# Will this change to a Trainium2 kernel pass its check?

The kernel runs 3 model parts in a row (ditl, santa, persimmon) on the 8 cores of one Trainium2 chip. It is written with Tile and Bass and kept as a source tree under src/, which a build step joins into one file. The check builds it, runs it in the instruction-level simulator with the race detector on, and compares the outputs with a reference. The source before the change passes.

## The change

~~~diff
--- a/src/persimmon/layer.py
+++ b/src/persimmon/layer.py
@@ -58,8 +58,15 @@
             values.sums(env, m, s, spread.pop())
     return step
 def collect(env):
-    m, steps = env.persimmon, (values.groups, values.mixes, lambda *args: None)
-    return lambda s, t: steps[t](env, m, s)
+    m = env.persimmon
+    def step(s, t):
+        if t in (0, 0.5, 1):
+            values.part(env, m, s, int(2 * t))
+        if t == 1:
+            values.weighted(env, m, s)
+        if t == 1.5:
+            values.mixes(env, m, s)
+    return step
 def mix(env, cc, slot):
     exchange.gather(cc, slot, env.persimmon.mixes[:], env.persimmon.mix[:], "R p k t -> S p R k t")
 def output(env, slot):
--- a/src/persimmon/values.py
+++ b/src/persimmon/values.py
@@ -2,7 +2,7 @@
 def sums(env, m, s, ready):
     nc, c, a = env.nc, env.consts, env.arena
     nc.tensor.wait_ge(s.dve.sem, ready)
-    ps, turned = a.bank(0), a.bank(2).bitcast(BF16)[0:64, 0:192]
+    ps, turned = a.bank(2), a.bank(3).bitcast(BF16)[0:64, 0:192]
     for h in range(4):
         nc.tensor.transpose(turned[:, 48 * h : 48 * h + 48], m.v[:, h, :], c.ident[0:48, 0:48])
     for i in range(9):
@@ -17,7 +17,7 @@
     by_pair = lambda ap: ap.rearrange("p (b h) -> p b h", h=4)
     s.dve.up(nc.vector.tensor_tensor(out=by_pair(m.vp[:]), in0=by_head(turned), in1=by_pair(m.vp[:]), op=MUL))
     s.free(s.pe, m.v, m.px, c.ident, c.ones)
-    s.free(s.dve, m.rec, m.vp, *a.banks(0, 2))
+    s.free(s.dve, m.rec, m.vp, *a.banks(2))
 def part(env, m, s, j):
     nc, o, v = env.nc, env.arena.bank(1), env.stream.get(f"c_v{j}")
     for g in range(8 * j, 8 * j + 8):
@@ -26,10 +26,8 @@
             last = nc.tensor.matmul(o[:, 16 * g : 16 * g + 16], v[:, g % 8, i * 128 : (i + 1) * 128], rhs, start=i == 0, stop=i == 3)
     s.pe.up(last)
     s.free(s.pe, v, m.px, env.arena.psum[1])
-def groups(env, m, s):
+def weighted(env, m, s):
     nc, o = env.nc, env.arena.bank(1)
-    for j in range(3):
-        part(env, m, s, j)
     nc.vector.wait_ge(s.pe.sem, s.pe.n)
     for rows in (slice(0, 64), slice(64, 128)):
         src = o[rows, 0:384].rearrange("p (g k n) -> p g k n", k=2, n=8)[:, :, rows.start // 64, :]
@@ -39,7 +37,7 @@
     s.free(s.dve, m.rec, m.vp, m.u, *env.arena.banks(0))
     m.mixed = s.dve.n
 def mixes(env, m, s):
-    nc, c, out = env.nc, env.consts, env.arena.bank(3)[:, 0:96]
+    nc, c, out = env.nc, env.consts, env.arena.bank(0)[:, 0:96]
     nc.tensor.wait_ge(s.dve.sem, m.mixed)
     for pair in range(2):
         for h in range(2):
@@ -48,5 +46,5 @@
     nc.scalar.wait_ge(s.pe.sem, s.pe.up(last))
     s.act.up(nc.scalar.copy(m.mix[:].rearrange("p r b -> p (r b)"), out))
     s.free(s.pe, m.u, c.stack)
-    s.free(s.act, m.mix, *env.arena.banks(2))
+    s.free(s.act, m.mix, *env.arena.banks(0))
 
--- a/src/santa/ffn.py
+++ b/src/santa/ffn.py
@@ -60,6 +60,8 @@
             def matmuls(bank):
                 for k in range(cfg.HID):
                     last = nc.tensor.matmul(bank, hids[k // 2][:, k % 2, t * 128 : (t + 1) * 128], ws[k // 2][:, k % 2, nb * 512 : (nb + 1) * 512], start=k == 0, stop=k == cfg.HID - 1)
+                    if between and k == 3:
+                        between(s, t - 0.5)
                 return last
             groups.run(matmuls, (nc.scalar, s.act, lambda bank: [nc.scalar.copy(part[:, t, :], bank)]))
             s.free(s.act, a.psum[groups.banks[t % 2]])
--- a/src/santa/layer.py
+++ b/src/santa/layer.py
@@ -31,6 +31,7 @@
         qkv.keys_values(env, m)
         exchange.settle(env, m.xt1)
         exchange.gather(cc, 1, m.kvs[:], m.kv[:], "R p k t -> S p R k t")
+        exchange.settle(env, m.kv)
         exchange.gather(cc, 2, m.xs0[:], m.xt0[:], "R p k i -> S p R k i")
         out.load(env, m)
         persimmon.load(env)
@@ -153,13 +154,16 @@
                     g(s, t) if callable(g) else g.get(t, lambda s: None)(s)
             return f
         down(env, cc, 0, 0, 2, 1, persimmon.score(env))
-        down(env, cc, 1, 0, 1, 2, steps({2: total((4,), 0, (0,), 4)}, persimmon.weigh(env)))
+        down(env, cc, 1, 0, 1, 2, steps({2: total((4, 5), 0, (0, 2), 4)}, persimmon.weigh(env)))
+        exchange.to_core_0(env, cc, *ready)
+        ready.clear()
+        for nb in (0, 2):
+            store(env, 0, nb)
         def go(env):
+            exchange.to_core_0(env, cc, *ready)
             persimmon.mix(env, cc, 3)
-            exchange.to_core_0(env, cc, *ready)
-            for nb in (0, 2, 1):
-                store(env, 0, nb)
-        down(env, cc, 2, 0, 3, 3, steps(persimmon.collect(env), {0: total((5,), 0, (2,), 5), 1: total((6,), 0, (1,), 4)}), go, last=True)
+            store(env, 0, 1)
+        down(env, cc, 2, 0, 3, 3, steps(persimmon.collect(env), {0: total((6,), 0, (1,), 5)}), go, last=True)
         late = [persimmon.output(env, 7)]
         warm.up(env, 4, 2, 0)
         late += add_up(env, (8,), 0, (3,), 1, 5, go=True)
~~~

## Review

The change touches persimmon/layer.py, persimmon/values.py, santa/ffn.py and santa/layer.py. In src/santa/layer.py, how are store, total, go and the slots of the down calls defined?

~~~text
$ cat -n src/santa/layer.py | sed -n '80,159p'
80	        with section(env, "b_ln2b", 1) as s:
81	            out.add(env, m, s, 0, 1, x)
82	            two.spread(s)
83	        ffn.up(env, m, 1, 2, env.b_up, {1: two.level})
84	        env.stream.pause()
85	        with section(env, "b_ln2c", 1) as s:
86	            two.turn(s, gains)
87	            s.free(s.dve, m.cols, *env.arena.banks(0))
88	            s.free(s.act, m.cols, *env.arena.banks(2))
89	        exchange.gather(cc, 3, m.h2s0[:], m.h20[:], "R p k i -> S p R k i")
90	        ffn.up(env, m, 1, 3, env.b_up)
91	        env.stream.pause()
92	        out.add_bias(env, m, 0, 4)
93	def down(env, cc, slot, g, nb, i, between=None, then=None, last=False):
94	    m = env.santa
95	    part = ffn.down(env, m, g, nb, i, between)
96	    if then:
97	        then(env)
98	    exchange.scatter(cc, slot, getattr(m, f"z{nb}")[:], part[:], "R (S i) t f -> S (R i) t f", i=16)
99	    if not last:
100	        env.stream.sent(part)
101	def add_up(env, slots, g, nbs, which, b, go=False):
102	    with section(env, f"b_sum{g}{nbs[0]}", which) as s:
103	        return sends(env, slots, g, nbs, ffn.add_up(env, env.santa, s, g, nbs, b, env.persimmon.work if g else None, go))
104	def sends(env, slots, g, nbs, ys):
105	    return [(slot, [env.y1[g][nb][r] for r in range(8)], y, env.y1[g][nb]) for slot, nb, y in zip(slots, nbs, ys)]
106	def store(env, g, nb):
107	    cols = slice(nb * 512, (nb + 1) * 512)
108	    with exchange.on_core_0(env):
109	        env.nc.sync.dma_start(out=env.outs[1][384 * g : 384 * g + 384, cols].rearrange("(r i) f -> r i f", i=48), in_=env.y1[g][nb])
110	def block_1(env):
111	    tc, m, stream = env.tc, env.santa, env.stream
112	    with tc.collective(replica_groups=ALL, shared_outs=[m.z0[:], m.z1[:], m.z2[:], m.z3[:]], sems=4) as cc:
113	        for i, nb in enumerate(out.ORDER):
114	            down(env, cc, i, 1, nb, i)
115	            ditl.store(env, i)
116	            if i:
117	                persimmon.load_projection(env, i - 1)
118	        ffn.up(env, m, 0, 0, env.b_up)
119	        stream.pause()
120	        ditl.store(env, 4)
121	        env.later += add_up(env, (1, 5), 1, (0, 2), 1, 6)
122	def block_0(env):
123	    tc, m, c, stream = env.tc, env.santa, env.persimmon, env.stream
124	    ready = []
125	    def total(slot, g, nbs, b, stats=None):
126	        return lambda s: ready.extend(sends(env, slot, g, nbs, ffn.add_up(env, m, s, g, nbs, b, stats)))
127	    with tc.collective(replica_groups=ALL, shared_outs=[c.hp[:], c.hs[:], c.xr[:], env.y1[1][:, :, :, :], m.z0[:]], sems=8) as cc:
128	        ffn.up(env, m, 0, 1, env.b_up, {1: total((2, 6), 1, (1, 3), 7, c.work)})
129	        stream.pause()
130	        ditl.store(env, 5)
131	        persimmon.load_values(env, (0,))
132	        ffn.up(env, m, 0, 2, env.b_up, {0: persimmon.level(env), 1: persimmon.norm(env)})
133	        stream.pause()
134	        persimmon.share(env, cc, 0, 7)
135	        exchange.to_core_0(env, cc, *env.later, *ready)
136	        ffn.up(env, m, 0, 3, env.b_up)
137	        stream.pause()
138	        stream.behind(c.h, c.hp)
139	        persimmon.load_values(env, (1, 2))
140	        persimmon.load_output(env)
141	        store(env, 1, 0)
142	        store(env, 1, 2)
143	        down(env, cc, 3, 0, 0, 0, persimmon.project(env), persimmon.rotate)
144	        persimmon.share_rows(env, cc, 4)
145	        store(env, 1, 1)
146	        store(env, 1, 3)
147	    landing = [m.z1[:], m.z2[:], m.z3[:], c.mixes[:], c.ys[:], env.y1[0][:, :, :, :]]
148	    with tc.collective(replica_groups=ALL, shared_outs=landing, sems=9) as cc:
149	        ready.clear()
150	        def steps(*fs):
151	            def f(s, t):
152	                for g in fs:
153	                    g(s, t) if callable(g) else g.get(t, lambda s: None)(s)
154	            return f
155	        down(env, cc, 0, 0, 2, 1, persimmon.score(env))
156	        down(env, cc, 1, 0, 1, 2, steps({2: total((4,), 0, (0,), 4)}, persimmon.weigh(env)))
157	        def go(env):
158	            persimmon.mix(env, cc, 3)
159	            exchange.to_core_0(env, cc, *ready)
~~~

How does src/santa/ffn.py run the matmuls, the between hook and the releases of banks?

~~~text
$ cat -n src/santa/ffn.py | sed -n '1,80p'
1	from src.common.groups import Groups
2	from src.common.section import section
3	from src.common.types import ACT, ADD
4	from src.santa import config as cfg
5	FIRST, SECOND = [*range(0, 5), *range(8, 13)], [*range(5, 8), *range(13, 16)]
6	def moving(m, g, k):
7	    if not g:
8	        return m.h2s0[:, :, k, :]
9	    return m.h2s1a[:, :, FIRST.index(k), :] if k in FIRST else m.h2s1b[:, :, SECOND.index(k), :]
10	def tokens(m, g):
11	    return (m.h2s1a, m.h2s1b) if g else (m.h2s0,)
12	def w_up(env):
13	    return [env.stream.get(f"b_up{j}") for j in range(4)]
14	def weights(env, n, k):
15	    return w_up(env)[k // 4][:, k % 4, n * 128 : (n + 1) * 128]
16	def up_first(env, m, bias):
17	    nc, a = env.nc, env.arena
18	    with section(env, "b_up1", 0) as s:
19	        for ks in (FIRST, SECOND):
20	            for n in range(4):
21	                for k in ks:
22	                    last = nc.tensor.matmul(a.bank(4 + n)[:, 0:384], weights(env, n, k), moving(m, 1, k), start=k == FIRST[0], stop=k == SECOND[-1])
23	                if ks is SECOND:
24	                    nc.scalar.wait_ge(s.pe.sem, s.pe.up(last))
25	                    s.act.up(gelu(env, m, s, 1, n, a.bank(4 + n), bias))
26	                    s.free(s.act, *a.banks(4 + n))
27	                    if n % 2:
28	                        s.free(s.act, getattr(m, f"hid1{n // 2}"))
29	        env.stream.go(nc.tensor)
30	        s.free(s.pe, m.h2s1a, m.h2s1b, *w_up(env))
31	        s.free(s.act, m.cols)
32	def gelu(env, m, s, g, n, bank, bias):
33	    out = getattr(m, f"hid{g}{n // 2}")[:, n % 2, :].rearrange("p (t s i) -> p s t i", t=3, s=8)
34	    return env.nc.scalar.activation(out, bank[:, 0:384].rearrange("p (s t i) -> p s t i", s=8, t=3), ACT.Gelu_apprx_tanh, bias=m.cols[:, bias + n : bias + n + 1])
35	def up(env, m, g, part, bias, steps={}):
36	    nc, a = env.nc, env.arena
37	    with section(env, f"b_up{g}{part}", part % 2) as s:
38	        groups = Groups(env, s, (4, 5))
39	        for n in (2 * part, 2 * part + 1):
40	            if n % 2 in steps:
41	                steps[n % 2](s)
42	            def matmuls(bank):
43	                for k in range(cfg.KT):
44	                    last = nc.tensor.matmul(bank[:, 0:384], weights(env, n, k), moving(m, g, k), start=k == 0, stop=k == cfg.KT - 1)
45	                return last
46	            groups.run(matmuls, (nc.scalar, s.act, lambda bank: [gelu(env, m, s, g, n, bank, bias)]))
47	            s.free(s.act, a.psum[4 + n % 2])
48	        if g == 0 and part == 3:
49	            nc.scalar.preload_act_table(ACT.Exp)
50	        env.stream.go(nc.tensor)
51	        s.free(s.pe, *tokens(m, g), *w_up(env))
52	        s.free(s.act, getattr(m, f"hid{g}{part}"), m.cols)
53	def down(env, m, g, nb, i, between=None):
54	    nc, a, hids = env.nc, env.arena, [getattr(m, f"hid{g}{i}") for i in range(4)]
55	    part = getattr(m, f"part{g}{nb % (4, 3)[g]}")
56	    ws = [env.stream.get(f"b_down{j}") for j in range(4)]
57	    with section(env, f"b_down{g}{nb}", i % 2) as s:
58	        groups = Groups(env, s, (6, 7) if i % 2 == 0 else (7, 6))
59	        for t in range(3):
60	            def matmuls(bank):
61	                for k in range(cfg.HID):
62	                    last = nc.tensor.matmul(bank, hids[k // 2][:, k % 2, t * 128 : (t + 1) * 128], ws[k // 2][:, k % 2, nb * 512 : (nb + 1) * 512], start=k == 0, stop=k == cfg.HID - 1)
63	                return last
64	            groups.run(matmuls, (nc.scalar, s.act, lambda bank: [nc.scalar.copy(part[:, t, :], bank)]))
65	            s.free(s.act, a.psum[groups.banks[t % 2]])
66	            out = s.act.n
67	            if between:
68	                between(s, t)
69	        env.stream.go(nc.tensor)
70	        s.free(s.pe, *hids, *ws)
71	        s.free(s.act, part, at=out)
72	    return part
73	def add_up(env, m, s, g, nbs, b, stats=None, go=False):
74	    nc, a, pair = env.nc, env.arena, nbs[0] % 2
75	    fold, ps, cols = env.consts.fold[:].rearrange("p t f -> p (t f)"), a.bank(b), slice(512 * pair, 512 * pair + 512)
76	    zs, y, x1 = [getattr(m, f"z{nb}") for nb in nbs], (m.ya, m.yb)[pair] if g else getattr(m, f"yo{nbs[0]}"), (m.x10, m.x11)[g]
77	    rows = slice(0, 128) if len(nbs) == 2 else slice(64 * (nbs[0] // 2), 64 * (nbs[0] // 2) + 64)
78	    if len(nbs) == 2:
79	        nc.tensor.matmul(ps, m.zeros[:], env.consts.blocks[0:1].rearrange("p b f -> p (b f)"), start=True, stop=False, skip_group_check=True)
80	    for t in range(3):
~~~

The new hook calls every between function at t of -0.5, 0.5 and 1.5 within the down matmuls, inside the accumulation of bank 6 or 7. What do project, score, weigh and collect of src/persimmon/layer.py do with such t?

~~~text
$ cat -n src/persimmon/layer.py | sed -n '1,80p'
1	from src.common import consts, exchange
2	from src.persimmon import keys, ln, out, plan, prepare, proj, scores, softmax, values, weights
3	from src.persimmon import rotate as turns
4	def load(env):
5	    m = env.persimmon = env.arena.table("c", plan.TABLE)
6	    prepare.load(env, m)
7	def coefficients(env):
8	    for t in (env.santa.ya, env.santa.yb, env.persimmon.work):
9	        env.nc.gpsimd.memset(t[:], 1.0)
10	    prepare.coefficients(env, env.persimmon)
11	    consts.ready_pool(env)
12	def turn_keys(env, ns, which, banks=(6, 7, 4, 5)):
13	    keys.turn(env, env.persimmon, ns, which, banks)
14	def load_projection(env, i):
15	    weights.projection(env, i)
16	def load_values(env, js):
17	    weights.values(env, js)
18	def load_output(env):
19	    weights.out(env)
20	def level(env):
21	    m = env.santa
22	    return lambda s: ln.level(env, env.persimmon, s, (m.ya, m.yb), m.pairs32)
23	def norm(env):
24	    return lambda s: ln.run(env, env.persimmon, s)
25	def share(env, cc, slot, slot2):
26	    m = env.persimmon
27	    exchange.scatter(cc, slot, m.hp[:], m.h[:].rearrange("p k t -> p (k t)"), "R (S i) f -> S (R i) f", i=16)
28	    exchange.gather(cc, slot2, m.hs[:].rearrange("p k t -> p (k t)"), m.hp[112:128, :], "R i f -> S (R i) f")
29	def share_rows(env, cc, slot):
30	    m, ys = env.persimmon, (env.santa.ya, env.santa.yb)
31	    exchange.from_core_7(env, cc, slot, m.xr[:], lambda r: ys[r // 2 % 2][64 * (r // 4) : 64 * (r // 4) + 48, (r % 2) * 256 : (r % 2 + 1) * 256])
32	    out.base(env, m)
33	def project(env):
34	    return lambda s, t: proj.run(env, env.persimmon, s) if t == 0 else None
35	def rotate(env):
36	    turns.run(env, env.persimmon)
37	def score(env):
38	    m, placed = env.persimmon, []
39	    def step(s, t):
40	        if t == 1:
41	            placed.append(turns.place(env, m, s))
42	            s.free(s.act, m.qm)
43	        if t == 2:
44	            placed.pop()()
45	            for j in range(3):
46	                scores.part(env, m, s, j)
47	            scores.free(env, m, s, 0, 2)
48	            env.nc.vector.wait_ge(s.dve.sem, s.dve.n)
49	            softmax.maxima(env, m, s)
50	    return step
51	def weigh(env):
52	    m, spread = env.persimmon, []
53	    def step(s, t):
54	        if t == 0:
55	            softmax.exponents(env, m, s)
56	            spread.append(softmax.spread(env, m, s))
57	        if t == 2:
58	            values.sums(env, m, s, spread.pop())
59	    return step
60	def collect(env):
61	    m, steps = env.persimmon, (values.groups, values.mixes, lambda *args: None)
62	    return lambda s, t: steps[t](env, m, s)
63	def mix(env, cc, slot):
64	    exchange.gather(cc, slot, env.persimmon.mixes[:], env.persimmon.mix[:], "R p k t -> S p R k t")
65	def output(env, slot):
66	    m = env.persimmon
67	    out.run(env, m)
68	    return slot, [m.ys[:, r, :] for r in range(8)], m.y[:], m.ys[:]
69	def finish(env):
70	    with exchange.on_core_0(env):
71	        env.nc.sync.dma_start(out=env.outs[2][:, :], in_=env.persimmon.ys[:].rearrange("p r f -> p (r f)"))
~~~

Which banks and semaphores do sums, part, groups and mixes of src/persimmon/values.py use, and what do they release?

~~~text
$ cat -n src/persimmon/values.py | sed -n '1,55p'
1	from src.common.types import ADD, BF16, MUL
2	def sums(env, m, s, ready):
3	    nc, c, a = env.nc, env.consts, env.arena
4	    nc.tensor.wait_ge(s.dve.sem, ready)
5	    ps, turned = a.bank(0), a.bank(2).bitcast(BF16)[0:64, 0:192]
6	    for h in range(4):
7	        nc.tensor.transpose(turned[:, 48 * h : 48 * h + 48], m.v[:, h, :], c.ident[0:48, 0:48])
8	    for i in range(9):
9	        nc.tensor.matmul(ps[:, 0:192].rearrange("p (g n) -> p g n", n=8), c.ones[:], m.px[:, :, i, :], start=i == 0, stop=i == 8)
10	    last = nc.tensor.matmul(ps[:, 192:384].rearrange("p (g n) -> p g n", n=8), c.ones[:], m.px[:, :, 8, :], start=False, stop=True, skip_group_check=True)
11	    nc.vector.wait_ge(s.pe.sem, s.pe.up(last))
12	    n = s.dve.up(nc.vector.reciprocal(m.rec[:], ps[:, 0:192]))
13	    nc.vector.wait_ge(s.dve.sem, n)
14	    n = s.dve.up(nc.vector.tensor_tensor(out=m.vp[:], in0=ps[0:64, 192:384], in1=m.rec[0:64], op=MUL))
15	    nc.vector.wait_ge(s.dve.sem, n)
16	    by_head = lambda ap: ap.rearrange("p (h b) -> p b h", h=4)
17	    by_pair = lambda ap: ap.rearrange("p (b h) -> p b h", h=4)
18	    s.dve.up(nc.vector.tensor_tensor(out=by_pair(m.vp[:]), in0=by_head(turned), in1=by_pair(m.vp[:]), op=MUL))
19	    s.free(s.pe, m.v, m.px, c.ident, c.ones)
20	    s.free(s.dve, m.rec, m.vp, *a.banks(0, 2))
21	def part(env, m, s, j):
22	    nc, o, v = env.nc, env.arena.bank(1), env.stream.get(f"c_v{j}")
23	    for g in range(8 * j, 8 * j + 8):
24	        for i in range(4):
25	            rhs = m.px[:, g, 2 * i : 2 * i + 2, :].rearrange("p k n -> p (k n)")
26	            last = nc.tensor.matmul(o[:, 16 * g : 16 * g + 16], v[:, g % 8, i * 128 : (i + 1) * 128], rhs, start=i == 0, stop=i == 3)
27	    s.pe.up(last)
28	    s.free(s.pe, v, m.px, env.arena.psum[1])
29	def groups(env, m, s):
30	    nc, o = env.nc, env.arena.bank(1)
31	    for j in range(3):
32	        part(env, m, s, j)
33	    nc.vector.wait_ge(s.pe.sem, s.pe.n)
34	    for rows in (slice(0, 64), slice(64, 128)):
35	        src = o[rows, 0:384].rearrange("p (g k n) -> p g k n", k=2, n=8)[:, :, rows.start // 64, :]
36	        s.dve.up(nc.vector.tensor_tensor(out=m.u[rows].rearrange("p (g n) -> p g n", n=8), in0=src, in1=m.rec[rows].rearrange("p (g n) -> p g n", n=8), op=MUL))
37	    nc.vector.wait_ge(s.dve.sem, s.dve.n)
38	    s.dve.up(nc.vector.tensor_tensor(out=m.u[0:64], in0=m.u[0:64], in1=m.vp[:], op=ADD))
39	    s.free(s.dve, m.rec, m.vp, m.u, *env.arena.banks(0))
40	    m.mixed = s.dve.n
41	def mixes(env, m, s):
42	    nc, c, out = env.nc, env.consts, env.arena.bank(3)[:, 0:96]
43	    nc.tensor.wait_ge(s.dve.sem, m.mixed)
44	    for pair in range(2):
45	        for h in range(2):
46	            at = 2 * pair + h
47	            last = nc.tensor.matmul(out[64 * h : 64 * h + 64, 48 * pair : 48 * pair + 48], c.stack[:], m.u[:, at:192:4], start=True, stop=True)
48	    nc.scalar.wait_ge(s.pe.sem, s.pe.up(last))
49	    s.act.up(nc.scalar.copy(m.mix[:].rearrange("p r b -> p (r b)"), out))
50	    s.free(s.pe, m.u, c.stack)
51	    s.free(s.act, m.mix, *env.arena.banks(2))
~~~

What do banks(n) and table stand for in the arena?

~~~text
$ cat -n src/common/arena.py | sed -n '1,28p'
1	from src.common.types import F32, KB, P
2	SLAB = 207 * KB
3	BANK = 512
4	class Arena:
5	    def __init__(self, nc, stack):
6	        self.nc = nc
7	        self.base = -(-nc.sbuf_base // 32) * 32
8	        self.slab = stack.enter_context(nc.sbuf_tensor("slab", [P, SLAB // 4], F32))
9	        assert nc.sbuf_base == self.base + SLAB
10	        pairs = [nc.alloc_psum_tensor(f"pair{i}", [P, 2, BANK], F32) for i in range(2)]
11	        self.psum = [pairs[0], pairs[0], pairs[1], pairs[1], *(nc.alloc_psum_tensor(f"bank{i}", [P, 1, BANK], F32) for i in range(4, 8))]
12	    def place(self, name, shape, dtype, at):
13	        size = 4 if dtype == F32 else 2
14	        for d in shape[1:]:
15	            size *= d
16	        assert at % 32 == 0 and at + size <= SLAB, (name, at, size)
17	        return self.nc.alloc_sbuf_tensor_at(name, list(shape), dtype, offset=self.base + at)
18	    def table(self, layer, rows):
19	        out = Table()
20	        for name, (shape, dtype, at) in rows.items():
21	            setattr(out, name, self.place(f"{layer}_{name}", shape, dtype, at))
22	        return out
23	    def bank(self, i, n=1):
24	        return self.psum[i][:, :, :] if n == 2 else self.psum[i][:, i % 2 if i < 4 else 0, :]
25	    def banks(self, *which):
26	        return list({id(self.psum[i]): self.psum[i] for i in which}.values())
27	class Table:
28	    pass
~~~

When does Groups.run count the PE and make the scalar engine wait, given increments issued inside matmuls?

~~~text
$ cat -n src/common/groups.py | sed -n '1,18p'
1	class Groups:
2	    def __init__(self, env, s, banks):
3	        self.env, self.s, self.banks, self.at = env, s, banks, 0
4	        self.freed = {b: None for b in banks}
5	    def run(self, matmuls, *outs):
6	        b = self.banks[self.at % len(self.banks)]
7	        self.at += 1
8	        for count, n in self.freed[b] or ():
9	            self.env.nc.tensor.wait_ge(count.sem, n)
10	        bank = self.env.arena.bank(b)
11	        n = self.s.pe.up(matmuls(bank))
12	        self.freed[b] = []
13	        for engine, count, f in outs:
14	            engine.wait_ge(self.s.pe.sem, n)
15	            for inst in f(bank):
16	                count.up(inst)
17	            self.freed[b].append((count, count.n))
18	        return bank
~~~

Line 73 of src/santa/ffn.py opens add_up, which takes its bank from b, and its z tiles and its rows from nbs. With two blocks it adds a zero matmul reading m.zeros and consts.blocks. Where does the santa plan place zeros, yo0, yo2 and z0 to z3?

~~~text
$ cat -n src/santa/plan.py | sed -n '1,56p'
1	from src.common.types import BF16, F32, KB
2	A = 4 * KB
3	T = A + 196 * KB
4	SLOTS = [A + (100 + 8 * i) * KB for i in range(12)]
5	TABLE = {
6	    "wf": ([128, 8, 512], BF16, A + 44 * KB),
7	    "ga": ([128, 2, 2, 8], BF16, A + 58 * KB + 512),
8	    "ga32": ([128, 2, 2, 8], F32, A + 58 * KB + 576),
9	    "fold": ([128, 2, 256], F32, A + 59 * KB),
10	    "rows": ([44, 128], BF16, A + 43 * KB),
11	    "cols": ([128, 44], F32, T + 6688),
12	    "bias": ([128, 4], F32, T + 6880),
13	    "work": ([128, 64], F32, A + 8 * KB),
14	    "brow": ([128, 1024], BF16, A),
15	    "xn": ([128, 1024], BF16, A + 6 * KB),
16	    **{f"xt{g}": ([128, 8, 48], BF16, A + 40 * KB + 768 * g) for g in range(2)},
17	    "xs0": ([128, 8, 8, 48], BF16, A + 12 * KB),
18	    "xs1": ([128, 8, 8, 48], BF16, A + 18 * KB),
19	    "kv": ([128, 2, 96], BF16, A + 42 * KB),
20	    "kvs": ([128, 8, 2, 96], BF16, A + 64 * KB),
21	    "q": ([128, 2, 768], BF16, A + 28 * KB),
22	    "kt": ([128, 768], BF16, A + 31 * KB),
23	    "vt": ([128, 768], BF16, A + 32 * KB + 512),
24	    "v": ([128, 6, 128], BF16, A + 34 * KB),
25	    "p": ([128, 3, 768], BF16, A + 18 * KB),
26	    "pt": ([128, 2, 768], BF16, A + 24 * KB),
27	    "mixq": ([128, 2, 128], BF16, A + 67 * KB),
28	    "nm": ([128, 12], F32, A + 67 * KB + 512),
29	    "sums": ([128, 12], F32, A + 67 * KB + 576),
30	    "rec": ([128, 12], F32, A + 67 * KB + 640),
31	    "mix0": ([128, 2, 384], BF16, A + 3 * KB + 512),
32	    "mix1": ([128, 2, 384], BF16, A + 2 * KB),
33	    "pairs32": ([128, 128], F32, A + 27 * KB),
34	    "pairs16": ([128, 128], BF16, A + 27 * KB + 512),
35	    "zeros": ([1, 128], BF16, A + 27 * KB + 768),
36	    **{f"po1{i}": ([128, 3, 512], BF16, SLOTS[5 + i // 2] + i % 2 * 3 * KB) for i in range(4)},
37	    **{f"po0{i}": ([128, 3, 512], BF16, A + (18, 21, 28, 31)[i] * KB) for i in range(4)},
38	    **{f"zo{g}{i}": ([128, 3, 512], BF16, SLOTS[8 + 2 * g + i // 2] + i % 2 * 3 * KB) for g in range(2) for i in range(4)},
39	    "x11": ([128, 1024], F32, A + 12 * KB),
40	    "x10": ([128, 1024], F32, A + 16 * KB),
41	    "xn21": ([128, 1024], BF16, A + 36 * KB),
42	    "xn20": ([128, 1024], BF16, A + 2 * KB),
43	    "h21a": ([128, 10, 48], BF16, A + 24 * KB),
44	    "h21b": ([128, 6, 48], BF16, A + 24 * KB + 960),
45	    "h20": ([128, 16, 48], BF16, A + 25 * KB + 512),
46	    "h2s1a": ([128, 8, 10, 48], BF16, A + 40 * KB),
47	    "h2s1b": ([128, 8, 6, 48], BF16, A + 47 * KB + 512),
48	    "h2s0": ([128, 8, 16, 48], BF16, A + 52 * KB),
49	    **{f"hid{g}{i}": ([128, 2, 384], BF16, A + (28 + 6 * g) * KB + 1536 * i) for g in range(2) for i in range(4)},
50	    **{f"part1{i}": ([128, 3, 512], BF16, (A + 20 * KB, SLOTS[11], SLOTS[11] + 3 * KB)[i]) for i in range(3)},
51	    **{f"part0{i}": ([128, 3, 512], BF16, A + (52 + 3 * i) * KB) for i in range(4)},
52	    **{f"z{i}": ([128, 3, 512], BF16, A + (64 + 3 * i) * KB) for i in range(4)},
53	    "ya": ([128, 512], BF16, A + 5 * KB),
54	    "yb": ([128, 512], BF16, A + 6 * KB),
55	    **{f"yo{i}": ([128, 512], BF16, A + (24 + i) * KB) for i in range(4)},
56	}
~~~

Where does the persimmon plan place its tiles, rec, vp, u, mix and work among them?

~~~text
$ cat -n src/persimmon/plan.py | sed -n '1,42p'
1	from src.common.types import BF16, F32, KB
2	A = 4 * KB
3	T = A + 196 * KB
4	TABLE = {
5	    "xn": ([128, 1024], BF16, A + 34 * KB),
6	    "h": ([128, 16, 48], BF16, A + 38 * KB),
7	    "hs": ([128, 16, 48], BF16, A + 40 * KB),
8	    "hp": ([128, 768], BF16, A + 41 * KB + 512),
9	    "t": ([128, 768], F32, A),
10	    "qkv": ([48, 2, 4, 64], F32, A),
11	    "qd": ([48, 4, 2, 64], BF16, A + 3 * KB),
12	    "v": ([48, 4, 64], BF16, A + 39 * KB + 512),
13	    "rot": ([48, 2, 4, 64], F32, A + 26 * KB),
14	    "t2": ([48, 2, 4, 64], F32, A + 10 * KB),
15	    "sel": ([128, 192, 8], F32, A + 40 * KB),
16	    "px": ([128, 24, 9, 8], BF16, A + 46 * KB),
17	    "rec": ([128, 192], F32, A + 50 * KB),
18	    "u": ([128, 192], BF16, A + 51 * KB),
19	    "vp": ([64, 192], F32, A + 34 * KB),
20	    "mixes": ([128, 8, 2, 48], BF16, A + 36 * KB + 512),
21	    "ys": ([48, 8, 256], BF16, A + 20 * KB),
22	    "bias": ([48, 3, 256], BF16, T),
23	    "base": ([48, 256], F32, T + 1536),
24	    "xr": ([48, 256], BF16, T + 2560),
25	    "bo": ([48, 256], BF16, T + 3072),
26	    "y": ([48, 256], BF16, T + 2560),
27	    "qm": ([128, 24, 2, 8], BF16, T + 4096),
28	    "s9": ([128, 24, 9], F32, T + 4864),
29	    "p9": ([128, 24, 9], BF16, T + 5728),
30	    "e9": ([128, 24, 9], F32, A + 34 * KB + 768),
31	    "small": ([128, 4, 32], F32, A + 35 * KB + 608),
32	    "mix": ([128, 2, 48], BF16, A + 9 * KB + 256),
33	    "gb": ([128, 2, 16], BF16, A + 9 * KB + 448),
34	    "gains": ([48, 2, 64], BF16, A + 9 * KB + 512),
35	    "angle": ([48, 2, 16], BF16, A + 9 * KB + 768),
36	    "cf": ([48, 2, 64], F32, T + 3584),
37	    "sf": ([48, 2, 32], F32, A + 8 * KB + 512),
38	    "work": ([128, 32], F32, A + 8 * KB + 768),
39	    "power": ([128, 2], F32, T + 6912 + 160),
40	    "ss": ([48, 24], F32, A + 9 * KB),
41	    "newc": ([48, 2, 4, 16], F32, T + 6176),
42	}
~~~

src/santa/plan.py line 35 puts zeros at A+27 KB+768, and src/persimmon/plan.py line 13 puts rot, 2048 bytes a partition, at A+26 KB, so the two share bytes. Who writes or reads zeros, rot and blocks across src/?

~~~text
$ grep -rnE 'zeros|\brot\b|blocks|pairs16|pairs32' src
src/ditl/attention.py:29:        return nc.vector.tensor_tensor(out=out, in0=src, in1=c.blocks[free : free + 64], op=MUL)
src/ditl/attention.py:81:        s.free(s.pe, m.q, m.k, m.v, m.pt, m.mw, m.mixq, c.ident, c.ones, c.blocks, *env.arena.banks(0))
src/ditl/attention.py:82:        s.free(s.dve, m.q, m.mw, m.mx, m.rec, m.mixq, c.blocks, *env.arena.banks(6, 7))
src/ditl/out.py:32:        s.free(s.pe, m.xn, c.ident, c.ones, c.blocks, *a.banks(2, 7))
src/common/warm.py:4:    return env.nc.tensor.matmul(env.arena.bank(bank), c.ones[:], c.blocks[:].rearrange("p b f -> p (b f)"), start=True, stop=True)
src/common/warm.py:17:        s.free(s.pe, c.ones, c.blocks, *env.arena.banks(bank))
src/common/consts.py:7:    "blocks": ([P, 4, P], BF16, 512),
src/common/consts.py:38:            pick(out=c.blocks[lo : lo + 64, b, :], in_=c.ones[lo : lo + 64, :], pattern=[[0, P]], compare_op=eq, fill=0.0, base=-b, channel_multiplier=1)
src/santa/plan.py:33:    "pairs32": ([128, 128], F32, A + 27 * KB),
src/santa/plan.py:34:    "pairs16": ([128, 128], BF16, A + 27 * KB + 512),
src/santa/plan.py:35:    "zeros": ([1, 128], BF16, A + 27 * KB + 768),
src/santa/ln.py:24:        s.free(s.pe, c.ident, m.xn, c.ones, c.blocks, *a.banks(7))
src/santa/ln.py:35:        norm.level(self.nc, s, xn[:], norm.chunks(x1), self.w, 2, cfg.EPS, c.minus_half, self.power, m.pairs32, self.env.arena.bank(0), idle)
src/santa/ln.py:36:        s.free(s.pe, m.pairs32)
src/santa/attention.py:84:        s.free(s.pe, m.q, m.kt, m.v, m.p, m.pt, m.mixq, c.ident, c.causal_t, c.ones, c.blocks)
src/santa/ffn.py:79:        nc.tensor.matmul(ps, m.zeros[:], env.consts.blocks[0:1].rearrange("p b f -> p (b f)"), start=True, stop=False, skip_group_check=True)
src/santa/ffn.py:94:    s.free(s.pe, *zs, env.consts.fold, *((m.zeros, env.consts.blocks) if len(nbs) == 2 else ()))
src/santa/out.py:10:    nc.vector.memset(m.zeros[:], 0.0)
src/santa/out.py:14:        nc.vector.tensor_scalar_mul(m.pairs32[rows].rearrange("p (b f) -> p b f", b=2), wide(c.ident32), 0.5)
src/santa/out.py:15:        nc.vector.tensor_copy(m.pairs16[rows].rearrange("p (b f) -> p b f", b=2), wide(c.ident))
src/santa/out.py:51:    nc.tensor.matmul(ps, m.pairs16[own], x[own, cols], start=True, stop=False, skip_group_check=True)
src/santa/out.py:64:    s.free(s.pe, m.pairs16, x, m.brow, c.ones, c.fold, *zs)
src/persimmon/layer.py:22:    return lambda s: ln.level(env, env.persimmon, s, (m.ya, m.yb), m.pairs32)
src/persimmon/plan.py:13:    "rot": ([48, 2, 4, 64], F32, A + 26 * KB),
src/persimmon/rotate.py:6:    v, rot, t2 = m.qkv[:], m.rot[:], m.t2[:]
src/persimmon/rotate.py:17:        s.dve.up(tt(out=rot, in0=v, in1=coef(m.cf, 64), op=MUL))
src/persimmon/rotate.py:20:        dve(s, tt(out=rot[:, :, :, 0 : 2 * n], in0=rot[:, :, :, 0 : 2 * n], in1=t2[:, :, :, 0 : 2 * n], op=ADD))
src/persimmon/rotate.py:22:        q4 = rot[:, 0].unsqueeze(2).broadcast_to([48, 4, 2, 64])
src/persimmon/rotate.py:24:        dve(s, tt(out=t2[:, 0], in0=rot[:, 0], in1=rot[:, 1], op=MUL))
src/persimmon/rotate.py:31:        s.free(s.dve, m.qkv, m.rot, m.t2, m.ss, m.qd, m.newc, m.cf, m.sf, c.parity)
~~~

src/santa/out.py line 10 is the one memset of zeros, and src/persimmon/rotate.py line 17 writes rot over its bytes, before the added read in down. As for the banks, where does the scores step keep its own, and which does it free before sums moves to banks 2 and 3?

~~~text
$ cat -n src/persimmon/scores.py | sed -n '1,17p'
1	from src.common.types import ADD, AX, MUL
2	def part(env, m, s, j):
3	    nc, c, a = env.nc, env.consts, env.arena
4	    kr, bank = env.stream.get(f"c_k{j}"), a.bank(j)
5	    for g in range(8):
6	        for k in range(4):
7	            at = (4 * g + k) * 16
8	            last = nc.tensor.matmul(bank[:, at : at + 16], kr[:, g, k * 128 : (k + 1) * 128], m.qm[:, 8 * j + g].rearrange("p k n -> p (k n)"), start=True, stop=True)
9	    nc.vector.wait_ge(s.pe.sem, s.pe.up(last))
10	    s.free(s.pe, kr)
11	    sel = m.sel[:, 64 * j : 64 * j + 64, :]
12	    n = s.dve.up(nc.vector.tensor_tensor(out=sel, in0=bank.rearrange("p (k n) -> p k n", n=8), in1=c.eight[:].unsqueeze(1).broadcast_to([128, 64, 8]), op=MUL))
13	    nc.vector.wait_ge(s.dve.sem, n)
14	    s.dve.up(nc.vector.tensor_reduce(out=m.s9[:, 8 * j : 8 * j + 8, 0:8], in_=sel.rearrange("p (g k) n -> p g k n", g=8), axis=AX, op=ADD))
15	def free(env, m, s, *banks):
16	    s.free(s.pe, m.qm)
17	    s.free(s.dve, m.sel, m.s9, m.qm, env.consts.eight, *env.arena.banks(*banks))
~~~

score has scores free banks 0 and 2, which stand for both pairs. Back to zeros and rot: does the library name a check for a read of an alias that another tensor has written?

~~~text
$ grep -rnE '[Bb]ad read|other tensor'"'"'s|another tensor'"'"'s|of another tensor|different tensor|wrote.*another|foreign|garbage' lib/concourse
(library or docs, not printed)
~~~

lib/concourse/bass_interp_rust.pyi line 462 says the simulator raises, by default, on reads of unwritten bytes or bytes of another tensor. What else does that passage tie to the check?

~~~text
$ cat -n lib/concourse/bass_interp_rust.pyi | sed -n '450,475p'
(library or docs, not printed)
~~~

The comment in the stub, lines 461-463, is on check_uninitialized_reads: at its default of True, reading bytes that are unwritten or were last written by another tensor raises; runs that do not test data values have it switched off. The added zero matmul then reads m.zeros after rot has been written over it. Does the check stop there?

## Verdict

1. The change totals blocks 0 and 2 of group 0 together: total((4, 5), 0, (0, 2), 4). With two blocks, src/santa/ffn.py lines 78-79 issue a matmul that reads m.zeros. Before, group 0 used one block per total and skipped it.
2. zeros lies at A+27 KB+768, 256 bytes (src/santa/plan.py line 35). rot, [48, 2, 4, 64] in F32, lies at A+26 KB and takes 2 x 4 x 64 x 4 = 2048 bytes (src/persimmon/plan.py line 13), so it ends at A+28 KB and covers zeros, on partition 0 too.
3. The grep over src/ shows one write of zeros, src/santa/out.py line 10. src/persimmon/rotate.py line 17 writes all of rot; it runs within block 0's first down (src/santa/layer.py line 143), before the new total. The read finds rot's bytes, which the simulator refuses: this fires.
4. sums moves to banks 2 and 3, one pair, and frees that pair. mixes moves to bank 0 and waits for m.mixed, the last DVE count of weighted. score frees both pairs. Closed.
5. The hook also passes t of -0.5, 0.5 and 1.5. project, score and weigh test exact integers; collect runs part 1 and mixes there. Groups takes its count after the matmuls return. Closed.
6. settle(m.kv) comes before the gather of xs0. Its effect on Pool order, and the earlier to_core_0, stay open but weigh less.

Forecast: bad read.

## The check

~~~text
tile_stack_ditl_santa_persimmon.py: 50 modules, 2122 lines
E   concourse.bass_interp.WorkerFailure: Worker process crashed during simulation: 1 (exit code 1), 2 (exit code 1), 3 (exit code 1), 4 (exit code 1), 5 (exit code 1), 6 (exit code 1), 7 (exit code 1), 8 (exit code 1)
E   Worker 1 raised RuntimeError: Attempt to read data for sbuf tensor timed_kernel/b_zeros_1616 (id: 123) accessed memory that's potentially conflicting with
E     - timed_kernel/c_rot_2648 (debug: Some(OpDebugInfo(OpDebugInfoData { op_name: None, tensorizer_id: None, filename: Some("tile_stack_ditl_santa_persimmon.py"), lineno: Some(36), bass_funcname: Some("common_arena__Arena.place"), kernel_name: Some("test_tile_stack_ditl_santa_persimmon:timed_kernel"), 
E    [len(self.mem_ids) = 230]
E   caused by RuntimeError: in instruction I-5767: OpDebugInfo(OpDebugInfoData { op_name: None, tensorizer_id: None, filename: Some("tile_stack_ditl_santa_persimmon.py"), lineno: Some(1691), bass_funcname: Some("santa_ffn__add_up"), kernel_name: Some("test_tile_stack_ditl_santa_persimmon:timed_kernel"), 
E   (The other workers' errors are in this exception's `raised`, and on stderr.)
1 failed
~~~

## Finding the cause

The verdict's step 3 holds: the message names b_zeros read in add_up over c_rot. The santa and persimmon plans both start at A = 4096. Does the ditl plan use bytes 3840 to 4096?

~~~text
$ cat -n src/ditl/plan.py | sed -n '1,51p'
1	from src.common.types import BF16, F32, KB
2	A = 4 * KB
3	TABLE = {
4	    "x": ([128, 1024], BF16, A),
5	    "x1": ([128, 1024], F32, A + 2 * KB),
6	    "xn": ([128, 1024], BF16, A + 6 * KB),
7	    "work": ([128, 64], F32, A + 8 * KB),
8	    "own": ([128, 32], F32, A + 8 * KB + 256),
9	    "cond": ([1, 128], BF16, A + 40 * KB),
10	    "th": ([1, 128], F32, A + 41 * KB),
11	    "srow": ([1, 128], BF16, A + 42 * KB),
12	    "sc": ([128, 1], BF16, A + 8 * KB + 448),
13	    "cols": ([128, 48], F32, A + 8 * KB + 480),
14	    "bmod": ([128, 64], F32, A + 8 * KB + 672),
15	    "rows": ([64, 128], BF16, A + 9 * KB + 32),
16	    "part0": ([16, 128], BF16, A + 9 * KB + 288),
17	    "part1": ([32, 128], BF16, A + 9 * KB + 544),
18	    "y": ([128, 1024], BF16, A + 10 * KB),
19	    "pt": ([128, 2, 8, 512], BF16, A + 12 * KB),
20	    "xs0": ([128, 8, 8, 64], BF16, A + 12 * KB),
21	    "xs1": ([128, 8, 8, 64], BF16, A + 20 * KB),
22	    **{f"hid{i}": ([128, 8, 128], BF16, A + (28 + 2 * i) * KB) for i in range(4)},
23	    "wf": ([128, 3, 8, 128], BF16, A + 28 * KB),
24	    "xt": ([128, 2, 8, 64], BF16, A + 34 * KB),
25	    "sh": ([128, 8], BF16, A + 36 * KB),
26	    "bm1": ([128, 2, 8], BF16, A + 36 * KB + 32),
27	    "qkb": ([128, 2], F32, A + 36 * KB + 64),
28	    "b3": ([1, 3, 128], BF16, A + 36 * KB + 128),
29	    "vrow": ([1, 128], BF16, A + 36 * KB + 896),
30	    "brow": ([128, 1024], BF16, A + 76 * KB),
31	    "q": ([128, 2, 2, 8, 64], BF16, A + 44 * KB),
32	    "k": ([128, 2, 2, 8, 64], BF16, A + 48 * KB),
33	    "v": ([128, 8, 2, 65], BF16, A + 52 * KB),
34	    "mw": ([128, 4, 128], BF16, A + 54 * KB + 256),
35	    "mixq": ([128, 8, 128], BF16, A + 55 * KB + 256),
36	    "rec": ([128, 4, 4], F32, A + 57 * KB + 256),
37	    "mx": ([128, 2, 4], F32, A + 57 * KB + 320),
38	    "mix0": ([128, 512], BF16, A + 58 * KB),
39	    "mix1": ([128, 512], BF16, A + 59 * KB),
40	    "mixes": ([128, 8, 2, 64], BF16, A + 60 * KB),
41	    "h2": ([128, 8, 128], BF16, A + 62 * KB),
42	    "h2p": ([128, 8, 128], BF16, A + 64 * KB),
43	    "ffs": ([128, 1024], BF16, A + 78 * KB),
44	    "ffp": ([128, 1024], BF16, A + 66 * KB),
45	    "gate0": ([128, 1024], F32, A + 68 * KB),
46	    "gate1": ([128, 1024], F32, A + 72 * KB),
47	    "tmp": ([128, 1024], F32, A + 80 * KB),
48	    "z0": ([8, 2048], BF16, A + 84 * KB),
49	    "z1": ([8, 4096], BF16, A + 88 * KB),
50	    "bgate": ([1, 2, 1024], BF16, A + 96 * KB),
51	}
~~~

Which other lines of src/ place memory by hand, outside the four tables?

~~~text
$ grep -rnE 'place\(|\.table\(|alloc_sbuf|sbuf_tensor|CACHE|SLAB' src
src/ditl/layer.py:26:    m = env.ditl = env.arena.table("a", plan.TABLE)
src/common/arena.py:2:SLAB = 207 * KB
src/common/arena.py:8:        self.slab = stack.enter_context(nc.sbuf_tensor("slab", [P, SLAB // 4], F32))
src/common/arena.py:9:        assert nc.sbuf_base == self.base + SLAB
src/common/arena.py:12:    def place(self, name, shape, dtype, at):
src/common/arena.py:16:        assert at % 32 == 0 and at + size <= SLAB, (name, at, size)
src/common/arena.py:17:        return self.nc.alloc_sbuf_tensor_at(name, list(shape), dtype, offset=self.base + at)
src/common/arena.py:21:            setattr(out, name, self.place(f"{layer}_{name}", shape, dtype, at))
src/common/stream.py:5:CACHE = 80 * KB
src/common/stream.py:30:        at = RING + slot * SLOT if slot < SLOTS else CACHE + (slot - SLOTS) * SLOT
src/common/stream.py:31:        t = self.env.arena.place(f"w_{name}", shape, BF16, at)
src/common/consts.py:24:    nc, c = env.nc, env.arena.table("const", TABLE)
src/santa/layer.py:9:    env.santa = env.arena.table("b", plan.TABLE)
src/persimmon/layer.py:5:    m = env.persimmon = env.arena.table("c", plan.TABLE)
src/persimmon/layer.py:41:            placed.append(turns.place(env, m, s))
src/persimmon/rotate.py:33:def place(env, m, s):
src/build.py:20:    return SRC.parent / (module.replace(".", "/") + ".py")
src/build.py:47:        self.prefix = "" if name == "src.main" else name.removeprefix("src.").replace(".", "_") + "__"
src/build.py:181:    def place(name):
src/build.py:186:                place(x)
src/build.py:191:            place(name)
src/build.py:195:        where.append((len(out), name.replace(".", "/") + ".py"))
~~~

The ditl plan has its lowest tensor at A = 4096, and the grep shows memory placed through the four tables and the stream at 80 KB and above. In src/common/consts.py the highest tensor below A, unused, ends at 3776+4 = 3780, so 3840 to 4096 is free. Does the kernel pass with zeros there?

The message names a read of b_zeros in add_up over bytes that c_rot wrote. src/santa/plan.py line 35 places zeros at A+27 KB+768, inside rot, which takes A+26 KB to A+28 KB (src/persimmon/plan.py line 13). src/santa/out.py line 10 fills zeros once; src/persimmon/rotate.py line 17 later writes rot. Before the change, the totals of group 0 took one block each and did not read zeros after that. The changed line total((4, 5), 0, (0, 2), 4) in block_0 passes two blocks, so line 79 of the unchanged add_up section reads zeros once more, after rot. The patch moves zeros to A-256 = 3840, where 256 bytes reach to 4096 and no table has a tensor.

~~~diff
--- a/src/santa/plan.py
+++ b/src/santa/plan.py
@@ -32,7 +32,7 @@
     "mix1": ([128, 2, 384], BF16, A + 2 * KB),
     "pairs32": ([128, 128], F32, A + 27 * KB),
     "pairs16": ([128, 128], BF16, A + 27 * KB + 512),
-    "zeros": ([1, 128], BF16, A + 27 * KB + 768),
+    "zeros": ([1, 128], BF16, A - 256),
     **{f"po1{i}": ([128, 3, 512], BF16, SLOTS[5 + i // 2] + i % 2 * 3 * KB) for i in range(4)},
     **{f"po0{i}": ([128, 3, 512], BF16, A + (18, 21, 28, 31)[i] * KB) for i in range(4)},
     **{f"zo{g}{i}": ([128, 3, 512], BF16, SLOTS[8 + 2 * g + i // 2] + i % 2 * 3 * KB) for g in range(2) for i in range(4)},
~~~

The read of zeros finds its own bytes and the kernel likely passes. What remains less sure is the settle of m.kv and the first to_core_0 before the last down, whose order on Pool was not followed through the library.

~~~text
tile_stack_ditl_santa_persimmon.py: 50 modules, 2122 lines
Relative error of output 0 in the simulator: 2.430e-03
Relative error of output 1 in the simulator: 4.882e-03
Relative error of output 2 in the simulator: 5.131e-03
1 passed
~~~

## Why

In src/santa/layer.py the change totals blocks 0 and 2 of group 0 in one call, and with two blocks add_up in src/santa/ffn.py (line 79) reads zeros. src/santa/plan.py put zeros at A+27 KB+768, inside the 2048 bytes of rot at A+26 KB. The one write of zeros, src/santa/out.py line 10, comes before src/persimmon/rotate.py line 17 fills rot, and the new total comes after. The failed run names b_zeros, c_rot and add_up. With zeros alone moved to A-256 and the rest of the change kept, the check passed.

In these runs, a constant filled once failed when a read was added after another tensor had been written over its bytes, and held where its reads came before that write or its bytes were its own.

Read before the verdict: src/santa/layer.py:80-159, src/santa/ffn.py:1-80, src/persimmon/layer.py:1-80, src/persimmon/values.py:1-55, src/common/arena.py:1-28, src/common/groups.py:1-18, src/santa/plan.py:1-56, src/persimmon/plan.py:1-42, src/persimmon/scores.py:1-17, lib/concourse/bass_interp_rust.pyi:450-475.
